# Will this change to a Trainium2 kernel pass its check?

The kernel runs 3 model parts in a row (ditl, santa, persimmon) on the 8 cores of one Trainium2 chip. It is written with Tile and Bass and kept as a source tree under src/, which a build step joins into one file. The check builds it, runs it in the instruction-level simulator with the race detector on, and compares the outputs with a reference. The source before the change passes.

## The change

~~~diff
--- a/src/common/stream.py
+++ b/src/common/stream.py
@@ -5,12 +5,21 @@
     def __init__(self, env, base):
         self.env, self.base, self.next, self.loads = env, base, 0, {}
         self.sems = [env.tc.alloc_semaphore(f"slot{i}") for i in range(SLOTS)]
+        self.gate, self.held, self.opened, self.passed = env.tc.alloc_semaphore("gate"), 0, 0, 0
+    def hold(self):
+        self.held += 1
+    def go(self, engine):
+        self.opened += 1
+        engine.nop().then_inc(self.gate, 1)
     def load(self, name, shape, srcs, slot=None, eng=None):
         slot = self.next % SLOTS if slot is None else slot
         self.next = slot + 1
         t = self.env.arena.place(f"w_{name}", shape, BF16, self.base + slot * SLOT)
         parts, done = srcs(t), {}
         with self.env.tc.tile_critical(name=f"load_{name}", done=done):
+            if self.passed < self.held:
+                self.passed = self.held
+                self.env.nc.sync.wait_ge(self.gate, self.held)
             for view, src in parts:
                 (eng or self.env.nc.sync).dma_start(out=view, in_=src).then_inc(self.sems[slot], 16)
             done[(self.sems[slot], 16 * len(parts))] = [t[:]]
--- a/src/ditl/ffn.py
+++ b/src/ditl/ffn.py
@@ -1,6 +1,7 @@
 from src.common.section import section
 from src.common.types import ACT
 from src.ditl import out
+from src.santa import fold
 def up(env, m):
     nc, a = env.nc, env.arena
     with section(env, "a_up") as s:
@@ -23,6 +24,7 @@
 def down(env, m):
     nc, a = env.nc, env.arena
     out.base(env, m, m.x1, 1, m.bd)
+    fold.weights(env, env.santa)
     with section(env, "a_down", 1) as s:
         for k in range(32):
             w = env.stream.get(f"a_down{k // 4}")
--- a/src/ditl/layer.py
+++ b/src/ditl/layer.py
@@ -1,48 +1,61 @@
-from src.common import columns, exchange, tokens
+from src.common import columns, consts, exchange, tokens
 from src.common.types import ALL
 from src.ditl import attention, ffn, ln, mod, out, plan, qkv, weights
 from src.santa import layer as santa
 from src.santa import weights as santa_weights
-def run(env):
-    nc, tc, m = env.nc, env.tc, env.arena.table("a", plan.TABLE)
-    env.ditl, c = m, env.consts
+def start(env):
+    nc, m = env.nc, env.ditl
+    for i, (p, n, rows) in enumerate(tokens.own_rows(env.ins["ditl_x"], env.pid)):
+        (nc.sync, nc.scalar)[i % 2].dma_start(out=m.x[p : p + n, :], in_=rows)
+    mod.load(env, m)
+    weights.mod(env)
+    weights.qkv(env)
     pack = columns.Pack(m.rows)
-    for p, n, rows in tokens.own_rows(env.ins["ditl_x"], env.pid):
-        nc.scalar.dma_start(out=m.x[p : p + n, :], in_=rows)
-    mod.load(env, m)
     for name in ("b_q", "b_k", "b_v", "b_up"):
         pack.load(nc.scalar, name, env.ins["ditl_" + name])
-    weights.mod(env)
-    weights.qkv(env)
-    qkv.prepare(env, m)
-    out.prepare(env, m)
-    ln.first(env, m)
+    qkv.load(env, m)
+    out.load(env, m)
+    return pack
+def run(env):
+    nc, tc = env.nc, env.tc
+    m = env.ditl = env.arena.table("a", plan.TABLE)
     with tc.collective(replica_groups=ALL, shared_outs=[m.hs0[:], m.hs1[:], m.modrow[:], m.mixes[:]], sems=4) as cc:
+        pack = start(env)
+        c = consts.build(env)
+        ln.first(env, m)
         exchange.gather(cc, 0, m.hs0[:], m.xt0[:], "R p k i -> S p R k i")
         exchange.gather(cc, 1, m.hs1[:], m.xt1[:], "R p k i -> S p R k i")
         mod.compute(env, m)
         exchange.gather(cc, 2, m.modrow[:], m.own_rows[:].unsqueeze(1), "R i o f -> S o R i f")
+        qkv.prepare(env, m)
         pack.turn(nc, env.arena.bank(7), c.ident)
         pack.out(nc, m.bias[:], "b_q", "b_v")
         pack.out(nc, m.bup[:], "b_up", "b_up")
+        env.stream.hold()
         weights.out(env)
         weights.up(env, range(0, 7))
         mod.spread(env, m)
         qkv.run(env, m)
+        weights.up(env, range(7, 8))
         out.base(env, m, m.x, 0, m.bo)
         attention.run(env, m)
         for g, mix in enumerate((m.mix0, m.mix1)):
             exchange.scatter(cc, 3, m.mixes[:, :, g, :], mix[:], "R p (S i) -> S p R i", wait=g == 1, acquire=m.mixes[:])
-    weights.up(env, range(7, 8))
+    env.stream.hold()
+    weights.down(env, range(0, 2))
     out.run(env, m)
-    weights.down(env, range(0, 4))
+    weights.down(env, range(2, 4))
+    santa.load(env)
     ffn.up(env, m)
-    weights.down(env, range(4, 8))
+    weights.down(env, range(4, 6))
+    santa_weights.projections(env)
+    weights.down(env, range(6, 8))
+    ffn.down(env, m)
     santa.early(env)
-    ffn.down(env, m)
-    santa_weights.out(env, range(6))
+def finish(env):
+    tc, m = env.tc, env.ditl
     with tc.collective(replica_groups=ALL, shared_outs=[env.y0_all[:, :, :]], sems=1) as cc:
         exchange.gather(cc, 0, env.y0_all[:, :, :], m.y[:], "R p f -> S R p f")
     for p, n, rows in tokens.all_rows(env.outs[0]):
-        nc.sync.dma_start(out=rows.rearrange("i r f -> r i f"), in_=env.y0_all[:, p : p + n, :])
+        env.nc.sync.dma_start(out=rows.rearrange("i r f -> r i f"), in_=env.y0_all[:, p : p + n, :])
 
--- a/src/ditl/mod.py
+++ b/src/ditl/mod.py
@@ -35,7 +35,7 @@
         for at, first, step in ((cfg.C_SCALE1, cfg.SCALE1, 8), (cfg.C_SHIFT1, cfg.SHIFT1, 8), (cfg.C_SCALE2, cfg.SCALE2, 1), (cfg.C_SHIFT2, cfg.SHIFT2, 1)):
             for k in range(8):
                 part = row[:, first + k : first + 1024 : 8] if step == 8 else row[:, first + 128 * k : first + 128 * k + 128]
-                last = nc.tensor.matmul(cols[:, at + k : at + k + 1], part, c.ones32[0:1, 0:1], start=True, stop=True)
+                last = nc.tensor.matmul(cols[:, at + k : at + k + 1], part, c.ones[0:1, 0:1], start=True, stop=True)
         nc.vector.wait_ge(s.pe.sem, s.pe.up(last))
         flat = m.cols[:].rearrange("p (a b k) -> p a b k", a=2, b=2)
         src = cols[:, 0:32].rearrange("p (a b k) -> p a b k", a=2, b=2)
@@ -45,10 +45,10 @@
         for g, first in enumerate((cfg.GATE1, cfg.GATE2)):
             for half in range(2):
                 bank = a.bank(2 + 2 * g + half)
-                n = s.pe.up(nc.tensor.matmul(bank, c.ones32[0:1, :], row[:, first + half * 512 : first + half * 512 + 512], start=True, stop=True))
+                n = s.pe.up(nc.tensor.matmul(bank, c.ones[0:1, :], row[:, first + half * 512 : first + half * 512 + 512], start=True, stop=True))
                 nc.scalar.wait_ge(s.pe.sem, n)
                 s.act.up(nc.scalar.copy(m.gate[:, g, half * 512 : (half + 1) * 512], bank))
-        s.free(s.pe, m.modrow, c.ones32, *a.banks(0, 2, 4, 5))
+        s.free(s.pe, m.modrow, c.ones, *a.banks(0, 2, 4, 5))
         s.free(s.dve, *a.banks(0, 1))
         s.free(s.act, m.gate, *a.banks(2, 4, 5))
 
--- a/src/ditl/out.py
+++ b/src/ditl/out.py
@@ -3,7 +3,7 @@
 from src.common.types import ADD, MUL
 from src.common.weights import broadcast
 from src.ditl import ln
-def prepare(env, m):
+def load(env, m):
     for name, dst in (("ditl_b_o", m.bo), ("ditl_b_down", m.bd)):
         env.nc.scalar.dma_start(out=dst[:], in_=broadcast(env.ins[name], 1024))
 def base(env, m, x, g, bias):
@@ -25,6 +25,8 @@
             for r in range(8):
                 last = nc.tensor.matmul(a.bank(nb), m.mixes[:, r].rearrange("p g i -> p (g i)"), ws[r // 4][:, r % 4, nb * 512 : (nb + 1) * 512], start=r == 0, stop=r == 7)
             s.pe.up(last)
+            if nb == 0:
+                env.stream.go(nc.tensor)
             residual(env, m, s, m.x1, nb, a.bank(nb), 0)
             norm.stats(nc, s, m.x1[:, nb * 512 : (nb + 1) * 512], m.work, nb)
         s.free(s.pe, *ws, m.mixes)
--- a/src/ditl/plan.py
+++ b/src/ditl/plan.py
@@ -7,7 +7,7 @@
     "work": ([128, 64], F32, A + 8 * KB),
     "own": ([128, 6], F32, A + 8 * KB + 256),
     "bm": ([6, 128], BF16, A + 8 * KB + 288),
-    "own_rows": ([6, 128], F32, A + 8 * KB + 544),
+    "own_rows": ([6, 128], BF16, A + 8 * KB + 544),
     "cond": ([128, 8], BF16, A + 9 * KB + 32),
     "th": ([128, 8], F32, A + 9 * KB + 64),
     "sc": ([128, 8], BF16, A + 9 * KB + 96),
@@ -34,7 +34,7 @@
     "bo": ([128, 1024], BF16, A + 64 * KB),
     "bd": ([128, 1024], BF16, A + 66 * KB),
     "gate": ([128, 2, 1024], F32, A + 68 * KB),
-    "modrow": ([1, 8, 6, 128], F32, A + 76 * KB),
+    "modrow": ([1, 8, 6, 128], BF16, A + 84 * KB),
     "xg": ([128, 1024], F32, A + 76 * KB),
     "tmp": ([128, 1024], F32, A + 80 * KB),
     "y": ([128, 1024], BF16, A + 10 * KB),
--- a/src/ditl/qkv.py
+++ b/src/ditl/qkv.py
@@ -2,6 +2,8 @@
 from src.common.types import ACT, ADD
 from src.common.weights import broadcast
 from src.ditl import ln
+def load(env, m):
+    env.nc.scalar.dma_start(out=m.bv[:], in_=broadcast(env.ins["ditl_b_v"], 128))
 def prepare(env, m):
     nc = env.nc
     for h, lo in ((0, 64), (1, 0)):
@@ -9,13 +11,14 @@
         nc.vector.memset(m.k[lo : lo + 64, h, :], 1.0)
     nc.gpsimd.memset(m.v[:], 1.0)
     nc.gpsimd.memset(m.mw[:], 0.0)
-    nc.scalar.dma_start(out=m.bv[:], in_=broadcast(env.ins["ditl_b_v"], 128))
 def run(env, m):
     nc, w, a = env.nc, env.stream.get("a_qkv"), env.arena
     with section(env, "a_qkv") as s:
         for g in range(2):
             cols = slice(g * 512, (g + 1) * 512)
             scaled = list(ln.modulate(env, m, s, g))
+            if g:
+                env.stream.go(nc.vector)
             banks = [a.bank(2 + 3 * g + i) for i in range(3)]
             for i in range(2):
                 for k in range(8):
--- a/src/main.py
+++ b/src/main.py
@@ -1,6 +1,5 @@
 from contextlib import ExitStack
 from concourse import mybir
-from src.common import consts
 from src.common.arena import Arena
 from src.common.env import Env
 from src.common.stream import Stream
@@ -24,9 +23,8 @@
     with ExitStack() as stack:
         env = Env(tc, ins, outs, Arena(nc, stack))
         stack.enter_context(tc.manual_schedule(engines={engines.PE, engines.Activation, engines.DVE, engines.Pool}))
-        env.pid = nc.partition_id()
+        env.pid = nc.partition_id([engines.SP, engines.Activation])
         env.stream = Stream(env, 104 * KB)
-        consts.build(env)
         ditl.run(env)
         santa.run(env)
         persimmon.run(env)
--- a/src/santa/attention.py
+++ b/src/santa/attention.py
@@ -4,7 +4,6 @@
 from src.santa import config as cfg
 def prepare(env, m):
     env.nc.gpsimd.memset(m.mw[:], 0.0)
-    env.nc.gpsimd.memset(m.mixes[:], 0.0)
     env.nc.gpsimd.memset(m.v[:], 1.0)
 def unit(env, m, index, g, h):
     nc, c = env.nc, env.consts
--- a/src/santa/ffn.py
+++ b/src/santa/ffn.py
@@ -15,6 +15,8 @@
             out = hid[:, n, :].rearrange("p (t s i) -> p s t i", t=3, s=8)
             gelu = lambda bank: [nc.scalar.activation(out, bank[:, 0:384].rearrange("p (s t i) -> p s t i", s=8, t=3), ACT.Gelu_apprx_tanh, bias=m.cols[:, bias + n : bias + n + 1])]
             groups.run(matmuls, (nc.scalar, s.act, gelu))
+            if g == 1 and n == 0:
+                env.stream.go(nc.tensor)
             s.free(s.pe, a.psum[4 + n % 2])
             s.free(s.act, a.psum[4 + n % 2])
         s.free(s.pe, h2s, *ws)
--- a/src/santa/layer.py
+++ b/src/santa/layer.py
@@ -1,32 +1,37 @@
 from src.common import exchange, tokens
 from src.common.types import ALL
+from src.ditl import layer as ditl
 from src.santa import attention, ffn, fold, ln, out, plan, qkv, weights
 def run(env):
     nc, tc, m = env.nc, env.tc, env.santa
     x, pack = env.ditl.y, env.pack_b
     ln.first(env, m, x)
-    attention.prepare(env, m)
     with tc.collective(replica_groups=ALL, shared_outs=[m.xs0[:], m.xs1[:], m.kvs[:], m.mixes[:]], sems=4) as cc:
+        attention.prepare(env, m)
         exchange.gather(cc, 0, m.xs1[:], m.xt[:, 1], "R p k i -> S p R k i")
         exchange.gather(cc, 1, m.xs0[:], m.xt[:, 0], "R p k i -> S p R k i")
         qkv.keys_values(env, m)
         exchange.gather(cc, 2, m.kvs[:], m.kv[:], "R p k t -> S p R k t")
+        env.stream.hold()
+        weights.out(env, (4, 5, 6, 7))
         qkv.queries(env, m)
         qkv.order(env, m)
-        weights.out(env, (6, 7))
-        weights.up(env)
         out.prepare(env, m, x)
         attention.run(env, m)
         for g, mix in ((1, m.mix1), (0, m.mix0)):
             exchange.scatter(cc, 3, m.mixes[:, :, :, 64 * g : 64 * g + 48], mix[:], "R p h (S i) -> S p R h i", wait=g == 0, acquire=m.mixes[:])
+    env.stream.hold()
+    weights.up(env)
     at = {name: pack.at[name][0] for name in pack.at}
     with tc.collective(replica_groups=ALL, shared_outs=[m.h2s0[:], m.h2s1[:]], sems=2) as cc:
         out.run(env, m, (at["g_m"], at["b_m"]))
         exchange.gather(cc, 0, m.h2s1[:], m.h2[:, 1], "R p k i -> S p R k i")
         exchange.gather(cc, 1, m.h2s0[:], m.h2[:, 0], "R p k i -> S p R k i")
+    env.stream.hold()
     weights.down(env)
     ffn.base(env, m)
     zs = [m.z0, m.z1, m.z2, m.z3]
+    ditl.finish(env)
     for g in (1, 0):
         with tc.collective(replica_groups=ALL, shared_outs=[z[:] for z in zs], sems=4) as cc:
             for part in range(4):
@@ -42,13 +47,14 @@
         with tc.collective(replica_groups=ALL, shared_outs=[dst[:, :, :]], sems=1) as cc:
             exchange.gather(cc, 0, dst[:, :, :], m.y[rows], "R p f -> S R p f")
         nc.sync.dma_start(out=env.outs[1][384 * g : 384 * g + 384, :].rearrange("(r i) f -> r i f", i=48), in_=dst[:, :, :])
+def load(env):
+    env.santa = env.arena.table("b", plan.TABLE)
+    env.pack_b = fold.load(env, env.santa)
+    env.nc.gpsimd.memset(env.santa.mixes[:], 0.0)
 def early(env):
-    nc = env.nc
-    m = env.santa = env.arena.table("b", plan.TABLE)
-    env.pack_b = fold.load(env, m)
-    weights.projections(env)
+    nc, m = env.nc, env.santa
     env.pack_b.turn(nc, env.arena.bank(3), env.consts.ident)
     env.pack_b.out(nc, m.cols[:], "b_q", "b_m")
-    fold.weights(env, m)
     fold.bias(env, m, env.pack_b)
+    weights.out(env, range(4))
 
--- a/src/santa/out.py
+++ b/src/santa/out.py
@@ -6,7 +6,7 @@
 def prepare(env, m, x):
     nc = env.nc
     for name, dst in (("santa_b_o", m.bo), ("santa_b_down", m.bd)):
-        nc.scalar.dma_start(out=dst[:], in_=broadcast(env.ins[name], 2048))
+        nc.gpsimd.dma_start(out=dst[:], in_=broadcast(env.ins[name], 2048))
     for b in range(2):
         cols = slice(b * 1024, (b + 1) * 1024)
         nc.gpsimd.tensor_tensor(out=m.x1[:, cols], in0=m.bo[:, cols], in1=x[:], op=ADD)
@@ -18,6 +18,8 @@
             bank, part = a.bank(4 + nb), slice(nb * 512, (nb + 1) * 512)
             for k in range(16):
                 last = nc.tensor.matmul(bank, m.mixes[:, k // 2, k % 2, :], ws[k // 2][:, k % 2, part], start=k == 0, stop=k == 15)
+                if nb + k == 0:
+                    env.stream.go(nc.tensor)
             nc.vector.wait_ge(s.pe.sem, s.pe.up(last))
             n = s.dve.up(nc.vector.tensor_tensor(out=m.x1[:, part], in0=bank, in1=m.x1[:, part], op=ADD))
             nc.vector.wait_ge(s.dve.sem, n)
--- a/src/santa/qkv.py
+++ b/src/santa/qkv.py
@@ -30,6 +30,7 @@
                 out, bias = m.q[:, h, g * 384 : (g + 1) * 384], m.bias[:, h : h + 1]
                 groups.run(matmuls, (nc.scalar, s.act, lambda bank: [nc.scalar.activation(out, bank[:, 0:384], ACT.Identity, bias=bias)]))
             s.free(s.pe, xs)
+        env.stream.go(nc.tensor)
         s.free(s.pe, m.wf, *a.banks(4, 5, 6, 7))
         s.free(s.act, m.q, m.bias, *a.banks(4, 5, 6, 7))
 def order(env, m):
~~~

## Review

The diff moves the memset of env.santa.mixes from attention.prepare in src/santa/attention.py to a new load() called before ffn.up in src/ditl/layer.py. Which lines place and use the tiles named mixes, modrow, xg and mw, and at which offsets?

~~~text
$ grep -rnE 'mixes|modrow|xg\b|\bmw\b|^[A-Z]+ *=|^[A-Z], ' src
src/ditl/config.py:1:T, D, HEADS, DH, F = 1024, 1024, 16, 64, 4096
src/ditl/config.py:2:EPS = 1e-6
src/ditl/config.py:3:SCALE = 0.125
src/ditl/config.py:4:KT = D // 128
src/ditl/config.py:5:MOD = 6
src/ditl/layer.py:20:    with tc.collective(replica_groups=ALL, shared_outs=[m.hs0[:], m.hs1[:], m.modrow[:], m.mixes[:]], sems=4) as cc:
src/ditl/layer.py:24:        exchange.gather(cc, 2, m.modrow[:], m.own_rows[:].unsqueeze(1), "R i o f -> S o R i f")
src/ditl/layer.py:35:            exchange.scatter(cc, 3, m.mixes[:, :, g, :], mix[:], "R p (S i) -> S p R i", wait=g == 1, acquire=m.mixes[:])
src/ditl/plan.py:2:A = 4 * KB
src/ditl/plan.py:3:TABLE = {
src/ditl/plan.py:26:    "mw": ([128, 4, 128], BF16, A + 54 * KB + 256),
src/ditl/plan.py:31:    "mixes": ([128, 8, 2, 64], BF16, A + 60 * KB),
src/ditl/plan.py:37:    "modrow": ([1, 8, 6, 128], F32, A + 76 * KB),
src/ditl/plan.py:38:    "xg": ([128, 1024], F32, A + 76 * KB),
src/ditl/mod.py:32:    row = m.modrow[:].rearrange("o r i f -> o (r i f)")
src/ditl/mod.py:51:        s.free(s.pe, m.modrow, c.ones32, *a.banks(0, 2, 4, 5))
src/ditl/attention.py:14:            return last, pair.rearrange("p b f -> p (b f)"), m.mw[:, index, free + i : free + i + 1]
src/ditl/attention.py:22:        return nc.tensor.transpose(t, m.mw[:, index, :], c.ident[:])
src/ditl/attention.py:52:        s.free(s.pe, m.q, m.k, m.v, m.pt, m.mw, m.mixq, c.ident, *env.arena.banks(*range(8)))
src/ditl/attention.py:53:        s.free(s.dve, m.q, m.mw, m.rec, m.mixq, c.blocks, *env.arena.banks(*range(8)))
src/ditl/ffn.py:37:        s.free(s.dve, m.tmp, m.xg, m.gate, m.y, *a.banks(0, 1))
src/ditl/qkv.py:11:    nc.gpsimd.memset(m.mw[:], 0.0)
src/ditl/out.py:11:    env.nc.gpsimd.tensor_tensor(out=m.xg[:], in0=m.tmp[:], in1=x[:], op=ADD)
src/ditl/out.py:17:    n = s.dve.up(nc.vector.tensor_tensor(out=out[:, cols], in0=m.tmp[:, cols], in1=m.xg[:, cols], op=ADD))
src/ditl/out.py:26:                last = nc.tensor.matmul(a.bank(nb), m.mixes[:, r].rearrange("p g i -> p (g i)"), ws[r // 4][:, r % 4, nb * 512 : (nb + 1) * 512], start=r == 0, stop=r == 7)
src/ditl/out.py:30:        s.free(s.pe, *ws, m.mixes)
src/ditl/out.py:33:        s.free(s.dve, m.tmp, m.x1, m.xn, m.xg, m.gate, m.work, m.cols, m.h2, *a.banks(0, 2))
src/main.py:11:EIGHT = ("core_a", "core_b", "hbm")
src/common/tokens.py:2:G = 48
src/common/tokens.py:3:HALF = 384
src/common/tokens.py:4:RUNS = [(0, 0, 48, 48), (48, 768, 16, 32), (64, 384, 48, 48), (112, 784, 16, 32)]
src/common/section.py:2:ENGINES = ("pe", "act", "dve", "pool", "sp")
src/common/arena.py:2:SLAB = 207 * KB
src/common/arena.py:3:BANK = 512
src/common/stream.py:2:SLOT = 8 * KB
src/common/stream.py:3:SLOTS = 12
src/common/consts.py:3:TABLE = {
src/common/consts.py:20:NEG = -(2.0**100)
src/common/types.py:4:ADD = mybir.AluOpType.add
src/common/types.py:5:SUB = mybir.AluOpType.subtract
(90 lines in all)
~~~

The printed part gave ditl modrow and xg at A + 76 KB and ditl mixes at A + 60 KB; santa lines lay past the cut. The diff runs santa.load before ffn.up. Where does the TABLE in src/santa/plan.py, used by that load, place mixes and its neighbours?

~~~text
$ cat -n src/santa/plan.py | sed -n '1,70p'
1	from src.common.types import BF16, F32, KB
2	A = 4 * KB
3	TABLE = {
4	    "wf": ([128, 8, 512], BF16, A + 44 * KB),
5	    "ga": ([128, 2, 2, 8], BF16, A + 52 * KB),
6	    "ga32": ([128, 2, 2, 8], F32, A + 52 * KB + 64),
7	    "fold": ([128, 2, 256], F32, A + 53 * KB),
8	    "rows": ([44, 128], BF16, A + 96 * KB),
9	    "cols": ([128, 44], F32, A + 8 * KB + 256),
10	    "bias": ([128, 4], F32, A + 8 * KB + 448),
11	    "work": ([128, 64], F32, A + 8 * KB),
12	    "bo": ([128, 2048], BF16, A + 67 * KB),
13	    "bd": ([128, 2048], BF16, A + 71 * KB),
14	    "xn": ([128, 1024], BF16, A + 6 * KB),
15	    "xt": ([128, 2, 8, 48], BF16, A + 40 * KB),
16	    "xs0": ([128, 8, 8, 48], BF16, A + 12 * KB),
17	    "xs1": ([128, 8, 8, 48], BF16, A + 18 * KB),
18	    "kv": ([128, 2, 96], BF16, A + 42 * KB),
19	    "kvs": ([128, 8, 2, 96], BF16, A + 24 * KB),
20	    "q": ([128, 2, 768], BF16, A + 28 * KB),
21	    "kt": ([128, 768], BF16, A + 31 * KB),
22	    "vt": ([128, 768], BF16, A + 32 * KB + 512),
23	    "v": ([128, 6, 129], BF16, A + 34 * KB),
24	    "mixes": ([128, 8, 2, 128], BF16, A + 36 * KB),
25	    "mb": ([4, 4, 384], BF16, A + 40 * KB + 512),
26	    "mw": ([128, 4, 4], BF16, A + 43 * KB + 512),
27	    "rec": ([128, 4, 4], F32, A + 43 * KB + 544),
28	    "pt": ([128, 2, 6, 384], BF16, A + 52 * KB),
29	    "mixq": ([128, 2, 3, 128], BF16, A + 61 * KB),
30	    "mix0": ([128, 2, 384], BF16, A + 64 * KB),
31	    "mix1": ([128, 2, 384], BF16, A + 65 * KB + 512),
32	    "x1": ([128, 2048], F32, A + 12 * KB),
33	    "xn2": ([128, 2048], BF16, A + 20 * KB),
34	    "h2": ([128, 2, 16, 48], BF16, A + 24 * KB),
35	    "h2s1": ([128, 8, 16, 48], BF16, A + 40 * KB),
36	    "h2s0": ([128, 8, 16, 48], BF16, A + 52 * KB),
37	    "hid0": ([128, 8, 384], BF16, A + 28 * KB),
38	    "hid1": ([128, 8, 384], BF16, A + 34 * KB),
39	    "part0": ([128, 3, 512], BF16, A + 20 * KB),
40	    "part1": ([128, 3, 512], BF16, A + 23 * KB),
41	    **{f"z{i}": ([128, 3, 512], BF16, A + (64 + 3 * i) * KB) for i in range(4)},
42	    "y": ([128, 2048], BF16, A + 4 * KB),
43	}
~~~

src/santa/plan.py:24 places mixes at A + 36 KB with 128*8*2/128 = 16 rows of 128 BF16, so 4 KB, and line 8 rows at A + 96 KB. Which ditl tiles in src/ditl/plan.py overlap A + 36 to 40 KB, wf, fold, cols, and the new modrow at A + 84 KB?

~~~text
$ cat -n src/ditl/plan.py | sed -n '1,50p'
1	from src.common.types import BF16, F32, KB
2	A = 4 * KB
3	TABLE = {
4	    "x": ([128, 1024], BF16, A),
5	    "x1": ([128, 1024], F32, A + 2 * KB),
6	    "xn": ([128, 1024], BF16, A + 6 * KB),
7	    "work": ([128, 64], F32, A + 8 * KB),
8	    "own": ([128, 6], F32, A + 8 * KB + 256),
9	    "bm": ([6, 128], BF16, A + 8 * KB + 288),
10	    "own_rows": ([6, 128], F32, A + 8 * KB + 544),
11	    "cond": ([128, 8], BF16, A + 9 * KB + 32),
12	    "th": ([128, 8], F32, A + 9 * KB + 64),
13	    "sc": ([128, 8], BF16, A + 9 * KB + 96),
14	    "cols": ([128, 32], F32, A + 9 * KB + 128),
15	    "bias": ([128, 3], F32, A + 9 * KB + 256),
16	    "bup": ([128, 32], F32, A + 9 * KB + 288),
17	    "rows": ([35, 128], BF16, A + 9 * KB + 416),
18	    "xt0": ([128, 8, 64], BF16, A + 10 * KB),
19	    "xt1": ([128, 8, 64], BF16, A + 11 * KB),
20	    "hs0": ([128, 8, 8, 64], BF16, A + 12 * KB),
21	    "hs1": ([128, 8, 8, 64], BF16, A + 20 * KB),
22	    "ht": ([128, 8, 1024], BF16, A + 28 * KB),
23	    "q": ([128, 2, 1024], BF16, A + 44 * KB),
24	    "k": ([128, 2, 1024], BF16, A + 48 * KB),
25	    "v": ([128, 8, 2, 65], BF16, A + 52 * KB),
26	    "mw": ([128, 4, 128], BF16, A + 54 * KB + 256),
27	    "mixq": ([128, 8, 128], BF16, A + 55 * KB + 256),
28	    "rec": ([128, 4, 4], F32, A + 57 * KB + 256),
29	    "mix0": ([128, 512], BF16, A + 58 * KB),
30	    "mix1": ([128, 512], BF16, A + 59 * KB),
31	    "mixes": ([128, 8, 2, 64], BF16, A + 60 * KB),
32	    "h2": ([128, 8, 128], BF16, A + 62 * KB),
33	    "bv": ([128, 128], BF16, A + 57 * KB + 512),
34	    "bo": ([128, 1024], BF16, A + 64 * KB),
35	    "bd": ([128, 1024], BF16, A + 66 * KB),
36	    "gate": ([128, 2, 1024], F32, A + 68 * KB),
37	    "modrow": ([1, 8, 6, 128], F32, A + 76 * KB),
38	    "xg": ([128, 1024], F32, A + 76 * KB),
39	    "tmp": ([128, 1024], F32, A + 80 * KB),
40	    "y": ([128, 1024], BF16, A + 10 * KB),
41	    "pt": ([128, 2, 8, 512], BF16, A + 12 * KB),
42	    "hid": ([128, 32, 128], BF16, A + 28 * KB),
43	}
~~~

src/ditl/plan.py:42 puts hid at A + 28 to 36 KB, ht at A + 28 to 44 KB (line 22); santa rows start at A + 96 KB, where the new BF16 modrow ends. The diff reorders weights.* loads behind gates. Which slots and queues do stream.load and get use, and who calls them?

~~~text
$ grep -rnE 'stream\.(load|get)|slot|weights\.[a-z_]+\(|^def .*(load|out|up|down|projections|qkv|mod)\(env|pid' src
src/ditl/layer.py:10:    for p, n, rows in tokens.own_rows(env.ins["ditl_x"], env.pid):
src/ditl/layer.py:15:    weights.mod(env)
src/ditl/layer.py:16:    weights.qkv(env)
src/ditl/layer.py:28:        weights.out(env)
src/ditl/layer.py:29:        weights.up(env, range(0, 7))
src/ditl/layer.py:36:    weights.up(env, range(7, 8))
src/ditl/layer.py:38:    weights.down(env, range(0, 4))
src/ditl/layer.py:40:    weights.down(env, range(4, 8))
src/ditl/layer.py:43:    santa_weights.out(env, range(6))
src/ditl/mod.py:4:def load(env, m):
src/ditl/mod.py:11:    ws = [env.stream.get(f"a_mod{j}") for j in range(2)]
src/ditl/weights.py:2:def mod(env):
src/ditl/weights.py:5:        env.stream.load(f"a_mod{j}", [128, 4, 768], lambda t, j=j: [(t[:], w[:, 4 * j : 4 * j + 4, :])])
src/ditl/weights.py:6:def qkv(env):
src/ditl/weights.py:8:    env.stream.load("a_qkv", [128, 3, 8, 128], lambda t: [(t[:, i], interleaved(env.ins[n], 0, 1024, 8)) for i, n in enumerate(names)])
src/ditl/weights.py:9:def out(env):
src/ditl/weights.py:11:        env.stream.load(f"a_o{j}", [128, 4, 1024], lambda t, j=j: [(t[:], tiled(env.ins["ditl_w_o"], 4 * j, 4))])
src/ditl/weights.py:12:def up(env, js):
src/ditl/weights.py:14:        env.stream.load(f"a_up{j}", [128, 8, 512], lambda t, j=j: [(t[:], tiled(env.ins["ditl_w_up"], 0, 8, (512 * j, 512 * j + 512)))])
src/ditl/weights.py:15:def down(env, js):
src/ditl/weights.py:17:        env.stream.load(f"a_down{j}", [128, 4, 1024], lambda t, j=j: [(t[:], tiled(env.ins["ditl_w_down"], 4 * j, 4))])
src/ditl/ffn.py:4:def up(env, m):
src/ditl/ffn.py:9:            ps, w = a.bank(4 + j % 4), env.stream.get(f"a_up{j}")
src/ditl/ffn.py:23:def down(env, m):
src/ditl/ffn.py:28:            w = env.stream.get(f"a_down{k // 4}")
src/ditl/qkv.py:14:    nc, w, a = env.nc, env.stream.get("a_qkv"), env.arena
src/ditl/out.py:22:    ws = [env.stream.get(f"a_o{j}") for j in range(2)]
src/main.py:27:        env.pid = nc.partition_id()
src/common/tokens.py:5:def own_rows(x, pid):
src/common/tokens.py:6:    return [(p, n, x[bass.ds(pid * step + t, n), :]) for p, t, n, step in RUNS]
src/common/stream.py:7:        self.sems = [env.tc.alloc_semaphore(f"slot{i}") for i in range(SLOTS)]
src/common/stream.py:8:    def load(self, name, shape, srcs, slot=None, eng=None):
src/common/stream.py:9:        slot = self.next % SLOTS if slot is None else slot
src/common/stream.py:10:        self.next = slot + 1
src/common/stream.py:11:        t = self.env.arena.place(f"w_{name}", shape, BF16, self.base + slot * SLOT)
src/common/stream.py:15:                (eng or self.env.nc.sync).dma_start(out=view, in_=src).then_inc(self.sems[slot], 16)
src/common/stream.py:16:            done[(self.sems[slot], 16 * len(parts))] = [t[:]]
src/common/env.py:7:        self.stream = self.consts = self.pid = None
src/common/exchange.py:4:def _land(cc, slot, inc, wait, acquire, sources=()):
src/common/exchange.py:5:    key = (id(cc), slot)
(88 lines in all)
~~~

The lines showed stream.load advancing slot modulo 12 at src/common/stream.py:9-11 and the ditl loaders at src/ditl/weights.py:2-17, while the santa loaders lay past the cut. The diff puts projections between down 4-5 and down 6-7. Which slots do santa's projections, out, up and down name?

~~~text
$ cat -n src/santa/weights.py | sed -n '1,40p'
1	from src.common.weights import tiled
2	def projections(env):
3	    ins, load, shape = env.ins, env.stream.load, dict(p=128, k=8)
4	    load("b_kv", [128, 2, 2, 8, 128], lambda t: [(t[:, i], ins[n].rearrange("(h p k) c -> p h k c", **shape)) for i, n in enumerate(("santa_w_k", "santa_w_v"))], slot=9)
5	    load("b_q", [128, 2, 8, 256], lambda t: [(t[:], ins["santa_w_q"].rearrange("(h p k) c -> p h k c", **shape))], slot=10)
6	def out(env, js):
7	    for j in js:
8	        env.stream.load(f"b_o{j}", [128, 2, 2048], lambda t, j=j: [(t[:], tiled(env.ins["santa_w_o"], 2 * j, 2))], slot=(11, 0, 1, 2, 3, 4, 9, 10)[j])
9	def up(env):
10	    for j in range(4):
11	        env.stream.load(f"b_up{j}", [128, 4, 1024], lambda t, j=j: [(t[:], tiled(env.ins["santa_w_up"], 4 * j, 4))], slot=5 + j)
12	def down(env):
13	    for j in range(4):
14	        env.stream.load(f"b_down{j}", [128, 2, 2048], lambda t, j=j: [(t[:], tiled(env.ins["santa_w_down"], 2 * j, 2))], slot=(11, 0, 1, 2)[j])
~~~

src/santa/weights.py:4-5 fix slots 9 and 10, so next is 11 and a_down6, a_down7 take slots 11 and 0. The diff runs fold.weights before pack_b.turn and splits fold.load off into load. Which tiles, banks and engines does src/santa/fold.py use in load, weights and bias?

~~~text
$ cat -n src/santa/fold.py | sed -n '1,62p'
1	from src.common import columns
2	from src.common.section import section
3	from src.common.types import ADD, MUL
4	def load(env, m):
5	    nc = env.nc
6	    for i, name in enumerate(("santa_g_a", "santa_b_a")):
7	        nc.scalar.dma_start(out=m.ga[:, i], in_=env.ins[name][:].rearrange("(h p k) -> p h k", p=128, k=8))
8	    pack = columns.Pack(m.rows)
9	    for name in ("b_q", "b_k", "b_v", "b_up", "g_m", "b_m"):
10	        pack.load(nc.scalar, name, env.ins["santa_" + name])
11	    return pack
12	def weights(env, m):
13	    nc, wkv, wq = env.nc, env.stream.get("b_kv"), env.stream.get("b_q")
14	    with section(env, "b_fold", 1) as s:
15	        s.dve.up(nc.vector.tensor_copy(m.ga32[:], m.ga[:]))
16	        nc.vector.wait_ge(s.dve.sem, s.dve.n)
17	        for k in range(8):
18	            for i, (w1, w2, view) in enumerate((
19	                (wq[:, 0, k, :], wq[:, 1, k, :], lambda t: t),
20	                (wkv[:, :, 0, k, :], wkv[:, :, 1, k, :], lambda t: t.rearrange("p (i c) -> p i c", i=2)),
21	            )):
22	                n = s.dve.up(nc.vector.tensor_scalar_mul(view(m.fold[:, i, :]), w2, m.ga32[:, 0, 1, k : k + 1]))
23	                nc.vector.wait_ge(s.dve.sem, n)
24	                s.dve.up(nc.vector.scalar_tensor_tensor(out=view(m.wf[:, k, 256 * i : 256 * i + 256]), in0=w1, scalar=m.ga32[:, 0, 0, k : k + 1], in1=view(m.fold[:, i, :]), op0=MUL, op1=ADD))
25	        s.free(s.dve, m.ga, m.ga32, m.fold, m.wf, wkv, wq)
26	def bias(env, m, pack):
27	    nc, wkv, wq, ps = env.nc, env.stream.get("b_kv"), env.stream.get("b_q"), env.arena.bank(3)
28	    with section(env, "b_bias", 0) as s:
29	        for i in range(4):
30	            for h in range(2):
31	                for k in range(8):
32	                    w = wq[:, h, k, 128 * i : 128 * i + 128] if i < 2 else wkv[:, i - 2, h, k, :]
33	                    last = nc.tensor.matmul(ps[:, i : i + 1], w, m.ga[:, 1, h, k : k + 1], start=h + k == 0, stop=h * k == 7)
34	        nc.vector.wait_ge(s.pe.sem, s.pe.up(last))
35	        s.dve.up(nc.vector.tensor_tensor(out=m.bias[:], in0=ps[:, 0:4], in1=m.cols[:, 0:4], op=ADD))
36	        s.free(s.pe, wkv, wq, m.ga, *env.arena.banks(2))
37	        s.free(s.dve, m.bias, m.cols, *env.arena.banks(2))
~~~

src/santa/fold.py:12-25 show weights on DVE alone, reading ga, wkv and wq, and not cols, so running ahead of pack_b.turn reads nothing unset there. santa.load now places table b before ffn.up writes hid. How does src/common/arena.py place a tile over another's bytes?

~~~text
$ cat -n src/common/arena.py | sed -n '1,60p'
1	from src.common.types import F32, KB, P
2	SLAB = 207 * KB
3	BANK = 512
4	class Arena:
5	    def __init__(self, nc, stack):
6	        self.nc = nc
7	        self.base = -(-nc.sbuf_base // 32) * 32
8	        self.slab = stack.enter_context(nc.sbuf_tensor("slab", [P, SLAB // 4], F32))
9	        assert nc.sbuf_base == self.base + SLAB
10	        pairs = [nc.alloc_psum_tensor(f"pair{i}", [P, 2, BANK], F32) for i in range(2)]
11	        self.psum = [pairs[0], pairs[0], pairs[1], pairs[1], *(nc.alloc_psum_tensor(f"bank{i}", [P, 1, BANK], F32) for i in range(4, 8))]
12	    def place(self, name, shape, dtype, at):
13	        size = 4 if dtype == F32 else 2
14	        for d in shape[1:]:
15	            size *= d
16	        assert at % 32 == 0 and at + size <= SLAB, (name, at, size)
17	        return self.nc.alloc_sbuf_tensor_at(name, list(shape), dtype, offset=self.base + at)
18	    def table(self, layer, rows):
19	        out = Table()
20	        for name, (shape, dtype, at) in rows.items():
21	            setattr(out, name, self.place(f"{layer}_{name}", shape, dtype, at))
22	        return out
23	    def bank(self, i, n=1):
24	        return self.psum[i][:, :, :] if n == 2 else self.psum[i][:, i % 2 if i < 4 else 0, :]
25	    def banks(self, *which):
26	        return list({id(self.psum[i]): self.psum[i] for i in which}.values())
27	class Table:
28	    pass
~~~

src/common/arena.py:12-17 place by fixed offset, so no lifetime is set there; santa mixes at A + 36 KB lies past hid's end. The memset of mixes now precedes the collective by far. How does src/common/exchange.py order remote writes into mixes, and which engines does it put waits on?

~~~text
$ cat -n src/common/exchange.py | sed -n '1,60p'
1	from src.common.types import ADD
2	class Due:
3	    total = {}
4	def _land(cc, slot, inc, wait, acquire, sources=()):
5	    key = (id(cc), slot)
6	    Due.total[key] = Due.total.get(key, 0) + inc
7	    if wait:
8	        cc.wait_inc(cc.sems[slot], Due.total.pop(key), acquire=[acquire], acquire_for_writing=list(sources))
9	def gather(cc, slot, dst, src, pattern, wait=True, acquire=None):
10	    inc = cc.remote_dma_broadcast_einops(dst, src, remote_sem=cc.sems[slot], repeat=pattern)
11	    _land(cc, slot, inc, wait, dst if acquire is None else acquire)
12	def scatter(cc, slot, dst, src, pattern, wait=True, acquire=None, **sizes):
13	    inc = cc.remote_dma_broadcast_einops(dst, src, remote_sem=cc.sems[slot], rearrange=pattern, sizes=sizes or None)
14	    _land(cc, slot, inc, wait, dst if acquire is None else acquire)
15	def reduce(cc, slot, dst, src, pattern, **sizes):
16	    inc = cc.remote_dma_broadcast_einops(dst, src, remote_sem=cc.sems[slot], reduce=pattern, op=ADD, sizes=sizes or None)
17	    _land(cc, slot, inc, True, dst, [src])
~~~

src/common/exchange.py:7-11 issue remote DMAs with the destination acquired on a wait; the moved mixes memset stays ahead of santa's collective. The diff also narrows partition_id, swaps ones32 for ones, types own_rows BF16 and delays consts.build. Who uses pid, ones, own_rows, y0_all and build, and with what shapes?

~~~text
$ grep -rnE 'pid\b|ones|own_rows|own\[|y0_all|def build|return c|consts = |def get|gpsimd\.(dma|memset)|shared_outs=.self' src
src/ditl/layer.py:10:    for p, n, rows in tokens.own_rows(env.ins["ditl_x"], env.pid):
src/ditl/layer.py:24:        exchange.gather(cc, 2, m.modrow[:], m.own_rows[:].unsqueeze(1), "R i o f -> S o R i f")
src/ditl/layer.py:44:    with tc.collective(replica_groups=ALL, shared_outs=[env.y0_all[:, :, :]], sems=1) as cc:
src/ditl/layer.py:45:        exchange.gather(cc, 0, env.y0_all[:, :, :], m.y[:], "R p f -> S R p f")
src/ditl/layer.py:47:        nc.sync.dma_start(out=rows.rearrange("i r f -> r i f"), in_=env.y0_all[:, p : p + n, :])
src/ditl/plan.py:10:    "own_rows": ([6, 128], F32, A + 8 * KB + 544),
src/ditl/mod.py:23:        nc.tensor.wait_ge(s.dve.sem, s.dve.up(nc.vector.tensor_copy(m.own[:], ps[:, 0 : cfg.MOD])))
src/ditl/mod.py:24:        n = s.pe.up(nc.tensor.transpose(t[0 : cfg.MOD, 0:128], m.own[:], c.ident32[:]))
src/ditl/mod.py:26:        s.dve.up(nc.vector.tensor_tensor(out=m.own_rows[:], in0=t[0 : cfg.MOD, 0:128], in1=m.bm[:], op=ADD))
src/ditl/mod.py:28:        s.free(s.dve, m.th, m.sc, m.cond, m.own, m.own_rows, m.bm, *env.arena.banks(2, 3))
src/ditl/mod.py:38:                last = nc.tensor.matmul(cols[:, at + k : at + k + 1], part, c.ones32[0:1, 0:1], start=True, stop=True)
src/ditl/mod.py:48:                n = s.pe.up(nc.tensor.matmul(bank, c.ones32[0:1, :], row[:, first + half * 512 : first + half * 512 + 512], start=True, stop=True))
src/ditl/mod.py:51:        s.free(s.pe, m.modrow, c.ones32, *a.banks(0, 2, 4, 5))
src/ditl/qkv.py:10:    nc.gpsimd.memset(m.v[:], 1.0)
src/ditl/qkv.py:11:    nc.gpsimd.memset(m.mw[:], 0.0)
src/main.py:27:        env.pid = nc.partition_id()
src/common/tokens.py:5:def own_rows(x, pid):
src/common/tokens.py:6:    return [(p, n, x[bass.ds(pid * step + t, n), :]) for p, t, n, step in RUNS]
src/common/stream.py:19:    def get(self, name):
src/common/consts.py:5:    "ones": ([P, P], BF16, 256),
src/common/consts.py:10:    "ones32": ([P, P], F32, 2560),
src/common/consts.py:21:def build(env):
src/common/consts.py:23:    env.consts = c
src/common/consts.py:25:    nc.gpsimd.memset(c.ones[:], 1.0)
src/common/consts.py:26:    nc.gpsimd.memset(c.ones32[:], 1.0)
src/common/consts.py:27:    nc.gpsimd.memset(c.minus_half[:], -0.5)
src/common/consts.py:28:    pick(out=c.ident[:], in_=c.ones[:], pattern=[[-1, P]], compare_op=mybir.AluOpType.is_equal, fill=0.0, base=0, channel_multiplier=1)
src/common/consts.py:29:    pick(out=c.ident32[:], in_=c.ones32[:], pattern=[[-1, P]], compare_op=mybir.AluOpType.is_equal, fill=0.0, base=0, channel_multiplier=1)
src/common/consts.py:32:            pick(out=c.blocks[lo : lo + 64, b, :], in_=c.ones[lo : lo + 64, :], pattern=[[0, P]],
src/common/consts.py:34:    nc.gpsimd.memset(c.causal[:], 0.0)
src/common/consts.py:35:    nc.gpsimd.memset(c.causal_t[:], 0.0)
src/common/consts.py:38:    nc.gpsimd.memset(c.fold[:], 0.0)
src/common/consts.py:48:    return c
src/common/env.py:7:        self.stream = self.consts = self.pid = None
src/common/env.py:8:        self.y0_all = self.nc.dram_tensor("y0_all", [8, 128, 1024], BF16)
src/santa/attention.py:6:    env.nc.gpsimd.memset(m.mw[:], 0.0)
src/santa/attention.py:7:    env.nc.gpsimd.memset(m.mixes[:], 0.0)
src/santa/attention.py:8:    env.nc.gpsimd.memset(m.v[:], 1.0)
src/santa/attention.py:29:            last = nc.tensor.matmul(bank[:, lo:384], c.ones[0:4, :], m.mb[:, index, lo:384], start=False, stop=True)
src/santa/attention.py:61:        s.free(s.pe, m.q, m.kt, m.v, m.pt, m.mw, m.mb, m.mixq, c.ident, c.ones, c.causal, c.causal_t, *everything)
(45 lines in all)
~~~

consts.build returns c (line 48), ones is BF16 [P, P] (line 5), y0_all is DRAM (env.py:8), and own_rows in tokens.py is pid's reader seen here. Gates make SP wait inside load's tile_critical, and SP is outside manual_schedule's set in src/main.py. How does Tile order SP instructions and criticals?

~~~text
$ grep -rnE 'manual_schedule|tile_critical|program order|priorit|shared_outs|remote_dma.*(engine|queue|gpsimd|Pool|SP)' docs
(library or docs, not printed)
~~~

At line 110 the docs page 02-tile.md has the default scheduler find the order by simulation: of the instructions that are ready, an idle engine gets the one ranked highest by priority, in most cases the earliest traced. SP could then issue gated b_up0 before b_o6 and b_o7, whose slots 9 and 10 fold.bias still reads. What does that page say critical sections wait for, and what time they take?

~~~text
$ cat -n docs/programming-models/02-tile.md | sed -n '108,187p'
cat: docs/programming-models/02-tile.md: No such file or directory
~~~

No page text came back, since the file lies under docs/trainium-docs/programming-models. The open hazard stays: SP may issue gated b_up0 before b_o6 and b_o7, whose slots free only after fold.bias (src/santa/fold.py:36). What order do critical sections on one engine keep, and what must they wait for at entry?

~~~text
$ cat -n docs/trainium-docs/programming-models/02-tile.md | sed -n '108,187p'
(library or docs, not printed)
~~~

The page says that the engines of a section without done= wait at its entry by default and that done= takes this wait away (lines 118-135); with done=, Tile holds a body instruction until what came before on its own tensors is done (line 153), with wider waits in the cases of lines 156-160. src/common/section.py, the tails of out.run and ffn.down, and persimmon stayed unread. Does the changed kernel pass the check?

## Verdict

1. The mixes memset moves from attention.prepare (src/santa/attention.py:7) to santa.load. mixes takes A+36 to 40 KB (santa plan:24). ditl hid ends at 28+8=36 KB (ditl plan:42), pt at 12 to 28 KB; ht, placed under another name at 28 to 44 KB, is an alias, which Tile orders outside section bodies and at their edges (line 154 of the page). The padding zeros likely survive, and the memset still precedes the santa collective. v and mw move inside it, at 34 and 43.5 KB, off xs0, xs1, kvs and mixes.
2. modrow in BF16 is 8*6*128*2 bytes = 12 KB, so A+84 to 96 KB, ending where santa rows begin. ones is BF16 [P, P] (consts.py:5). The rounding likely stays within tolerance.
3. fold.weights reads ga, wkv and wq, not cols (fold.py:12-25), so running before pack_b.turn is safe.
4. projections leave next at 11, so a_down6 and a_down7 take slots 11 and 0; b_o0 and b_o1 reuse them after ffn.down.
5. The heaviest risk is deadlock: SP is not in manual order, so gated b_up0 (slot 5) may precede b_o6 and b_o7 (slots 9, 10, held until fold.bias). With done=, a body instruction waits for its own tensors, outside the page's wider cases (lines 156-160), and the diff opens this gate after the first matmul of santa's out.run, which reads ws[0]. That likely resolves it, but section.py was not read, so its use of done= is open, as are SP's order of x loads before gate 1 and the detector's view of the gate. These weigh less than the closed lines.

Forecast: passes.

## The check

~~~text
tile_stack_ditl_santa_persimmon.py: 47 modules, 1525 lines
Relative error of output 0 in the simulator: 2.323e-03
Relative error of output 1 in the simulator: 4.622e-03
Relative error of output 2 in the simulator: 4.882e-03
1 passed
~~~

## What the pass rests on

The changed kernel passed with relative errors up to 4.882e-03, so the hazards left open did not fire. The memset of santa mixes ahead of the collective's entry may carry most of the safety. Where does lib/concourse/tile.py state what shared_outs signals at entry and what a later local write then meets?

~~~text
$ grep -rnE 'shared_outs|def collective|acquire_for_writing' lib/concourse/tile.py
(library or docs, not printed)
~~~

The search of lib/concourse/tile.py pointed to the class text around line 629 and to the entry at 2329-2342. A memset moved past the entry is the candidate break. What do lines 608-687 say about local accesses to shared_outs between the entry signal and the arrivals?

~~~text
$ cat -n lib/concourse/tile.py | sed -n '608,687p'
(library or docs, not printed)
~~~

The class text was requested from line 608. What does the entry say about which earlier work its signal waits for, and about local writes after it?

~~~text
$ cat -n lib/concourse/tile.py | sed -n '2329,2400p'
(library or docs, not printed)
~~~

lib/concourse/tile.py lines 2353-2356 say that, except on HBM pairs, it is the first step of the entry barrier that carries the shared buffers. In load the memset of mixes is traced ahead of that collective. What does the check report if the memset follows the sends of the kvs gather on Pool?

The memset of santa mixes in load stands ahead of the santa collective, whose entry signal lists m.mixes among its shared_outs, so each core clears the tile before other cores may scatter into it. With the memset moved behind out.prepare in run, the signal and the kvs gather have gone out before it, and a faster core's scatter through slot 3 has no order against this core's clear. The race detector should report the local write against the remote one.

~~~diff
--- a/src/santa/layer.py
+++ b/src/santa/layer.py
@@ -17,6 +17,7 @@
         qkv.queries(env, m)
         qkv.order(env, m)
         out.prepare(env, m, x)
+        nc.gpsimd.memset(m.mixes[:], 0.0)
         attention.run(env, m)
         for g, mix in ((1, m.mix1), (0, m.mix0)):
             exchange.scatter(cc, 3, m.mixes[:, :, :, 64 * g : 64 * g + 48], mix[:], "R p h (S i) -> S p R h i", wait=g == 0, acquire=m.mixes[:])
@@ -50,7 +51,6 @@
 def load(env):
     env.santa = env.arena.table("b", plan.TABLE)
     env.pack_b = fold.load(env, env.santa)
-    env.nc.gpsimd.memset(env.santa.mixes[:], 0.0)
 def early(env):
     nc, m = env.nc, env.santa
     env.pack_b.turn(nc, env.arena.bank(3), env.consts.ident)
~~~

A data race is likely: RaceCondition on the b_mixes bytes between the Pool memset of one core and the remote DMA write of another core's scatter.

~~~text
tile_stack_ditl_santa_persimmon.py: 47 modules, 1525 lines
E   concourse.bass_interp.WorkerRaceCondition: Worker process crashed during simulation: 1 (exit code 1), 2 (exit code 1), 3 (exit code 1), 4 (exit code 1), 5 (exit code 1), 6 (exit code 1), 7 (exit code 1), 8 (exit code 1)
E   Worker 1 raised bass_rust.RaceCondition: Multi-core race on timed_kernel/b_mixes_1128: prior op issued by core 0, current op issued by core 4 (detected on core 0)
E   WRITE(timed_kernel/b_mixes_1128) without proper synchronization with prior op WRITE(timed_kernel/b_mixes_1128) which is core 0 Pool instruction #40, but this WRITE is only synchronized with core 0 Pool instructions through #33.
E   Prior Instruction I-1886 :  PL Memset out=[dt.bfloat16@timed_kernel/b_mixes_1128_set:[[2048, 128], [1, 2048]]] mode=Const constant=0  update:S[Pool_88]++1 layer=timed_kernel
E   Current Instruction I-2183 :  PL RemoteDMABroadcastHostgenTriggerAnt wait:S[Pool_88]>=29 out=[dt.bfloat16@timed_kernel/b_mixes_1128_set+64:[[2048, 128], [128, 16], [1, 48]]] in=[dt.bfloat16@timed_kernel/b_mix1_1135_set:[[768, 128], [1, 768]]] contiguous_bytes=96 remote_sem=131 remote_sem_name=collective_7_88 local_sem_update=SyncUpdate(sync_type='semaphore', id=145, ant_name='DMAHOSTGEN2_88', update_mode='sem-add-imm', update_value=16, update_reg=None) src_stride_d=96 src_stride_i=262144 src_stride_j=768 dst_stride_s=512 dst_stride_i=262144 dst_stride_j=256 dim_i=128 dim_j=2 dst_shared=False cce=0 cce_dtype=0 replica_group_size=8 port_peer_only=False  layer=timed_kernel
E   Prior WRITE AP: PhysicalAccessPattern(ap=[[2048, 128], [1, 2048]], offset=0, dtype=dt.bfloat16, dynamic_ap_info=None, memref='timed_kernel/b_mixes_1128', memsetref='timed_kernel/b_mixes_1128_set', shape_register=None, bass_ap=None)
E   Current WRITE AP: PhysicalAccessPattern(ap=[[2048, 128], [128, 2], [1, 48]], offset=1088, dtype=dt.bfloat16, dynamic_ap_info=None, memref='timed_kernel/b_mixes_1128', memsetref='timed_kernel/b_mixes_1128_set', shape_register=None, bass_ap=None)
E   Shadow view of prior WRITE:1315
E   Shadow view of current WRITE:1457
E   Prior Instruction Traceback:
E     File "test_sim_stack_ditl_santa_persimmon.py", line 1161, in test_tile_stack_ditl_santa_persimmon
E       _rtest()
E     File "test_sim_stack_ditl_santa_persimmon.py", line 867, in test_tile_stack_ditl_santa_persimmon
E       _ret = tile_stack_ditl_santa_persimmon_kernel(tc, ins, outs)
E     File "src/main.py:29, in tile_stack_ditl_santa_persimmon_kernel
E       santa_layer__run(env)
E     File "src/santa/layer.py:20, in santa_layer__run
E       nc.gpsimd.memset(m.mixes[:], 0.0)
E   Current Instruction Traceback:
E     File "test_sim_stack_ditl_santa_persimmon.py", line 1161, in test_tile_stack_ditl_santa_persimmon
E       _rtest()
E     File "test_sim_stack_ditl_santa_persimmon.py", line 867, in test_tile_stack_ditl_santa_persimmon
E       _ret = tile_stack_ditl_santa_persimmon_kernel(tc, ins, outs)
E     File "src/main.py:29, in tile_stack_ditl_santa_persimmon_kernel
E       santa_layer__run(env)
E     File "src/santa/layer.py:23, in santa_layer__run
E       common_exchange__scatter(cc, 3, m.mixes[:, :, :, 64 * g : 64 * g + 48], mix[:], "R p h (S i) -> S p R h i", wait=g == 0, acquire=m.mixes[:])
E     File "src/common/exchange.py:13, in common_exchange__scatter
E       inc = cc.remote_dma_broadcast_einops(dst, src, remote_sem=cc.sems[slot], rearrange=pattern, sizes=sizes or None)
E     File "concourse/tile.py", line 989, in remote_dma_broadcast_einops
E     File "concourse/bass.py", line 830, in remote_dma_broadcast_einops
E   (The other workers' errors are in this exception's `raised`, and on stderr.)
1 failed
~~~

## Why

The change moves the memset of santa's `mixes` out of `attention.prepare`, which now runs inside the collective, to `load` in `src/santa/layer.py`. It is thus still traced ahead of the collective that lists `m.mixes` in `shared_outs`, and that version passed. In the second run this memset alone was moved inside the collective, behind the gathers and `out.prepare`, and the check failed with RaceCondition: core 4's scatter into core 0's `mixes` was synchronized with core 0's Pool instructions through #33 only, and the memset was #40. The runs do not test a memset inside but ahead of the gathers, nor the gate semaphore, the slot order or the BF16 `modrow` apart. In these runs, clearing santa's `mixes` ahead of the collective that shares it held, and clearing it inside, behind `out.prepare`, raced with another core's scatter.

Read before the verdict: src/santa/plan.py:1-70, src/ditl/plan.py:1-50, src/santa/weights.py:1-40, src/santa/fold.py:1-62, src/common/arena.py:1-60, src/common/exchange.py:1-60, docs/programming-models/02-tile.md:108-187, docs/trainium-docs/programming-models/02-tile.md:108-187.
